# Will this change to a Trainium2 kernel pass its check?

The kernel runs 3 model parts in a row (pythia1b, helium, granmoe) on the 8 cores of one Trainium2 chip. It is written with Tile and Bass and kept as a source tree under src/, which a build step joins into one file. The check builds it, runs it in the instruction-level simulator with the race detector on, and compares the outputs with a reference. The source before the change passes.

## The change

~~~diff
--- a/src/common/exchange.py
+++ b/src/common/exchange.py
@@ -12,11 +12,6 @@
         self.slot += 1
         inc = self.cc.remote_dma_broadcast_einops(dst, src, remote_sem=sem, **pattern)
         self.cc.wait_inc(sem, inc, acquire=[dst])
-    def probe(self, dst, src):
-        sem = self.cc.sems[self.slot]
-        self.slot += 1
-        inc = self.cc.remote_dma_broadcast_einops(dst, src, remote_sem=sem, repeat="R p t -> S p R t")
-        self.cc.wait_inc(sem, inc, acquire=[dst], block_collective=True)
     def scatter_parts(self, dst, src):
         self.send(dst, src, rearrange="R p S t -> S p R t")
     def gather_tiles(self, dst, src):
--- a/src/common/rms.py
+++ b/src/common/rms.py
@@ -6,10 +6,11 @@
     for i, sq in enumerate(squares):
         inst = nc.tensor.matmul(out, lhsT=k.use(k.ones)[:], rhs=sq, start=first and i == 0, stop=last and i == len(squares) - 1)
     return k.pe.up(inst)
-def inverse_root(k, bank, done, sums, out, features, eps):
+def inverse_root(k, bank, done, sums, out, features, eps, then):
     nc = k.nc
     wait(nc.scalar, done)
     bank.free = k.act.up(nc.scalar.activation(out=out, in_=sums, func=ACT.Sqrt, bias=eps, scale=1.0 / features))
+    nc.scalar.preload_act_table(then)
     wait(nc.vector, bank.free)
     return k.dve.up(nc.vector.reciprocal(out=out, in_=out))
 
--- a/src/granmoe/norm.py
+++ b/src/granmoe/norm.py
@@ -5,6 +5,7 @@
 from src.helium.config import LAST
 def rows(k, s):
     nc, p, he = k.nc, k.gr, k.he
+    nc.scalar.preload_act_table(ACT.Sqrt)
     bank = k.banks.next(s)
     wait(nc.tensor, bank.free)
     out = bank.f[:, 0:K * ROWS]
@@ -27,7 +28,7 @@
     p = k.gr
     bank = k.banks.next(s)
     summed = rms.add_squares(k, bank.f[:, 0:ROWS], [p.sq[:, c, :] for c in range(K)], True, True, bank.free, squared)
-    there = rms.inverse_root(k, bank, summed, bank.f[:, 0:ROWS], p.root[:], 128 * K, k.use(k.eps)[:, 0:1])
+    there = rms.inverse_root(k, bank, summed, bank.f[:, 0:ROWS], p.root[:], 128 * K, k.use(k.eps)[:, 0:1], ACT.Exp)
     s.frees(summed, p.sq)
     s.frees(there, p.root)
     return there
--- a/src/helium/norm.py
+++ b/src/helium/norm.py
@@ -23,5 +23,5 @@
         read[c % 2] = rms.add_squares(k, bank.f[:, 0:ROWS], [p.sq[c % 2][:, i, :] for i in range(4)], c == 0, c == 3, there)
         yield None
     s.frees(read[1], *p.sq)
-    yield rms.inverse_root(k, bank, read[1], bank.f[:, 0:ROWS], p.root[:], 128 * K, k.use(k.eps)[:, 0:1])
+    yield rms.inverse_root(k, bank, read[1], bank.f[:, 0:ROWS], p.root[:], 128 * K, k.use(k.eps)[:, 0:1], ACT.Silu)
 
--- a/src/pythia1b/scores.py
+++ b/src/pythia1b/scores.py
@@ -1,4 +1,5 @@
 from src.common import softmax
+from src.common.names import ACT
 from src.common.order import wait
 from src.pythia1b.config import HEAD_TILES, Q
 def tile(k, s, i):
@@ -15,6 +16,7 @@
     return done, there
 def emit(k, s):
     p = k.py
+    k.nc.scalar.preload_act_table(ACT.Exp)
     for i in (2, 3, 0, 1):
         done, there = tile(k, s, i)
         k.mark["p", i], k.mark["scores"] = there, done
--- a/src/schedule.py
+++ b/src/schedule.py
@@ -1,8 +1,8 @@
 from src.common import rows, setup
 from src.common.exchange import Exchange
 from src.common.kernel import Kernel
+from src.common.names import ACT
 from src.common.order import Section, wait
-from src.common.names import BF
 from src.granmoe import keys, load as granmoe_load, mix as granmoe_mix, norm as granmoe_norm, output, project as granmoe_project
 from src.granmoe import rotation, scores as granmoe_scores
 from src.granmoe.plan import Plan as GranmoePlan
@@ -19,8 +19,7 @@
     targets = [*k.py.recv[LATE], *k.py.recv[EARLY], *k.py.y, k.he.last_recv, k.gr.recv, k.he.all_rows, k.py.all_rows[EARLY]]
     drams = [k.he.recv_dram[:, :, :, :], k.py.all_rows[LATE][:, :, :]]
     with tc.manual_schedule():
-        k.pd = [k.nc.dram_tensor(f"probe{i}", [128, 8, 2], BF) for i in range(3)]
-        k.x = Exchange(k, [t[:] for t in targets] + drams + [t[:, :, :] for t in k.pd], 15)
+        k.x = Exchange(k, [t[:] for t in targets] + drams, 14)
         first_rows(k)
         attention_and_late_rows(k)
         late_exchange(k)
@@ -32,7 +31,6 @@
 def first_rows(k):
     weights = load.weights(k)
     setup.early(k)
-    k.x.probe(k.pd[0][:, :, :], k.ones[:, 0:2])
     with Section(k) as s:
         load.rows(k, s)
         k.stream.batch(s, k.small[0], k.vectors[0].loads(), k.nc.scalar)
@@ -42,21 +40,20 @@
     load.residual(k)
     project.emit(k)
     rotation.emit(k)
-    k.x.probe(k.pd[1][:, :, :], k.py.v[:, 0, 0:2])
 def attention_and_late_rows(k):
     p = k.py
     with Section(k) as s:
         k.stream.run(s, helium_load.gate_up(k, 0))
         scores.emit(k, s)
-        up.tiles(k, s, LATE, (0, 1))
+        up.tiles(k, s, LATE, (0, 1, 2))
         mix.turn(k, s, LATE)
-        up.tiles(k, s, LATE, (2,))
+        up.tiles(k, s, LATE, (3,))
         mix.values(k, s, LATE)
-        up.tiles(k, s, LATE, (3,))
+        up.tiles(k, s, LATE, (4,))
         mix.turn(k, s, EARLY)
-        up.tiles(k, s, LATE, (4,))
+        up.tiles(k, s, LATE, (5,))
         mix.values(k, s, EARLY)
-        up.tiles(k, s, LATE, (5, 6, 7))
+        up.tiles(k, s, LATE, (6, 7))
         s.frees(k.mark["scores"], p.q, p.k)
     with Section(k) as s:
         tables.residual(k, s)
@@ -74,13 +71,15 @@
         fold.tile(k, s, LATE, 1)
     k.x.gather_tiles(p.y[1][:], p.own[LATE][1][:])
     with Section(k) as s:
-        up.tiles(k, s, EARLY, (3, 4, 5, 6, 7))
+        up.tiles(k, s, EARLY, (3, 4))
+        wait(k.nc.sync, k.mark["hid", EARLY, 4])
+        k.stream.run(s, helium_load.gate_up(k, 1))
+        up.tiles(k, s, EARLY, (5, 6, 7))
         rows.turn(k, s, p.own[LATE], p.rows[LATE])
+        k.nc.scalar.preload_act_table(ACT.Sqrt)
 def helium(k):
     with Section(k) as s:
         gains = helium_norm.gains(k, s)
-        wait(k.nc.sync, gains[8])
-        k.stream.run(s, helium_load.gate_up(k, 1))
         gate.emit(k, s, gains, helium_norm.squares(k, s), range(4))
     with Section(k) as s:
         gate.emit(k, s, None, None, range(4, 7))
~~~

## Review

Nothing has been printed yet beyond the change itself, which removes two probes, reorders up.tiles against mix, and moves the load gate_up 1 earlier. Which sections, waits and loads does src/schedule.py set around these places?

~~~text
$ cat -n src/schedule.py | sed -n '1,80p'
1	from src.common import rows, setup
2	from src.common.exchange import Exchange
3	from src.common.kernel import Kernel
4	from src.common.order import Section, wait
5	from src.common.names import BF
6	from src.granmoe import keys, load as granmoe_load, mix as granmoe_mix, norm as granmoe_norm, output, project as granmoe_project
7	from src.granmoe import rotation, scores as granmoe_scores
8	from src.granmoe.plan import Plan as GranmoePlan
9	from src.helium import down as helium_down, fold as helium_fold, gate, load as helium_load, norm as helium_norm
10	from src.helium.plan import Plan as HeliumPlan
11	from src.pythia1b import down, fold, load, mix, norm, project, scores, tables, up
12	from src.pythia1b.config import EARLY, LATE
13	from src.pythia1b.plan import Plan as PythiaPlan
14	EVEN, ODD = range(0, 16, 2), range(1, 16, 2)
15	def run(tc, ins, outs):
16	    k = Kernel(tc, ins, outs)
17	    setup.place(k)
18	    k.py, k.he, k.gr = PythiaPlan(k), HeliumPlan(k), GranmoePlan(k)
19	    targets = [*k.py.recv[LATE], *k.py.recv[EARLY], *k.py.y, k.he.last_recv, k.gr.recv, k.he.all_rows, k.py.all_rows[EARLY]]
20	    drams = [k.he.recv_dram[:, :, :, :], k.py.all_rows[LATE][:, :, :]]
21	    with tc.manual_schedule():
22	        k.pd = [k.nc.dram_tensor(f"probe{i}", [128, 8, 2], BF) for i in range(3)]
23	        k.x = Exchange(k, [t[:] for t in targets] + drams + [t[:, :, :] for t in k.pd], 15)
24	        first_rows(k)
25	        attention_and_late_rows(k)
26	        late_exchange(k)
27	        helium(k)
28	        granmoe(k)
29	        ends(k)
30	        k.x.close()
31	    k.arena.close()
32	def first_rows(k):
33	    weights = load.weights(k)
34	    setup.early(k)
35	    k.x.probe(k.pd[0][:, :, :], k.ones[:, 0:2])
36	    with Section(k) as s:
37	        load.rows(k, s)
38	        k.stream.batch(s, k.small[0], k.vectors[0].loads(), k.nc.scalar)
39	        k.stream.batch(s, k.small[1], k.vectors[1].loads() + load.angles(k) + granmoe_load.angles(k), k.nc.sync)
40	        k.stream.run(s, weights)
41	        norm.emit(k, s)
42	    load.residual(k)
43	    project.emit(k)
44	    rotation.emit(k)
45	    k.x.probe(k.pd[1][:, :, :], k.py.v[:, 0, 0:2])
46	def attention_and_late_rows(k):
47	    p = k.py
48	    with Section(k) as s:
49	        k.stream.run(s, helium_load.gate_up(k, 0))
50	        scores.emit(k, s)
51	        up.tiles(k, s, LATE, (0, 1))
52	        mix.turn(k, s, LATE)
53	        up.tiles(k, s, LATE, (2,))
54	        mix.values(k, s, LATE)
55	        up.tiles(k, s, LATE, (3,))
56	        mix.turn(k, s, EARLY)
57	        up.tiles(k, s, LATE, (4,))
58	        mix.values(k, s, EARLY)
59	        up.tiles(k, s, LATE, (5, 6, 7))
60	        s.frees(k.mark["scores"], p.q, p.k)
61	    with Section(k) as s:
62	        tables.residual(k, s)
63	    for j, which in enumerate((EVEN, ODD)):
64	        with Section(k) as s:
65	            down.tiles(k, s, LATE, which)
66	        k.x.scatter_parts(p.recv[LATE][j][:], p.part[LATE][j][:])
67	def late_exchange(k):
68	    p = k.py
69	    with Section(k) as s:
70	        up.tiles(k, s, EARLY, (0, 1, 2))
71	        fold.tile(k, s, LATE, 0)
72	    k.x.gather_tiles(p.y[0][:], p.own[LATE][0][:])
73	    with Section(k) as s:
74	        fold.tile(k, s, LATE, 1)
75	    k.x.gather_tiles(p.y[1][:], p.own[LATE][1][:])
76	    with Section(k) as s:
77	        up.tiles(k, s, EARLY, (3, 4, 5, 6, 7))
78	        rows.turn(k, s, p.own[LATE], p.rows[LATE])
79	def helium(k):
80	    with Section(k) as s:
~~~

src/schedule.py showed two probe calls at lines 35 and 45 and the up.tiles order at lines 51 to 59; the rest of helium, granmoe and ends is unread. Which sends, waits and loads follow from line 79 on?

~~~text
$ cat -n src/schedule.py | sed -n '79,150p'
79	def helium(k):
80	    with Section(k) as s:
81	        gains = helium_norm.gains(k, s)
82	        wait(k.nc.sync, gains[8])
83	        k.stream.run(s, helium_load.gate_up(k, 1))
84	        gate.emit(k, s, gains, helium_norm.squares(k, s), range(4))
85	    with Section(k) as s:
86	        gate.emit(k, s, None, None, range(4, 7))
87	        keys.pad(k, s)
88	        k.stream.run(s, helium_load.down(k))
89	        k.stream.run(s, granmoe_load.cache(k, "k"))
90	        k.stream.run(s, granmoe_load.projections(k))
91	        k.stream.run(s, granmoe_load.cache(k, "v"))
92	        k.stream.run(s, granmoe_load.output(k))
93	    with Section(k) as s:
94	        helium_down.tiles(k, s, range(8))
95	    k.x.send(k.he.last_recv[:], k.he.last[:], repeat="R p d t -> S p R d t")
96	    with Section(k) as s:
97	        helium_down.tiles(k, s, range(8, 16))
98	        output.zeros(k, s)
99	    k.x.send(k.he.recv_dram[:, :, :, :], k.he.part[:], rearrange="R p (S a) t -> S p R a t")
100	def granmoe(k):
101	    p = k.py
102	    k.x.gather_rows(p.all_rows[LATE][:, :, :], p.rows[LATE][:])
103	    with Section(k) as s:
104	        down.tiles(k, s, EARLY, EVEN)
105	    k.x.scatter_parts(p.recv[EARLY][0][:], p.part[EARLY][0][:])
106	    with Section(k) as s:
107	        mark = k.stream.load(s, k.he.recv, k.he.recv[:], k.he.recv_dram[:, :, :, :])
108	        s.frees(mark, k.he.recv_dram)
109	        keys.pairs(k, s, range(12))
110	        down.tiles(k, s, EARLY, ODD[:3])
111	        h, squared = granmoe_norm.rows(k, s)
112	        down.tiles(k, s, EARLY, ODD[3:4])
113	        root = granmoe_norm.root(k, s, squared)
114	        there = granmoe_project.emit(k, s, h, root)
115	        down.tiles(k, s, EARLY, ODD[4:5])
116	        new = granmoe_project.turn(k, s, there)
117	        down.tiles(k, s, EARLY, ODD[5:6])
118	        there = granmoe_scores.emit(k, s)
119	        down.tiles(k, s, EARLY, ODD[6:8])
120	    k.x.scatter_parts(p.recv[EARLY][1][:], p.part[EARLY][1][:])
121	    with Section(k) as s:
122	        there = granmoe_mix.turn(k, s, there)
123	        marks = [helium_fold.tile(k, s, 0)]
124	        there = granmoe_mix.values(k, s, there, new)
125	        marks.append(helium_fold.tile(k, s, 1))
126	        output.project(k, s, there)
127	    k.x.send(k.gr.recv[:], k.gr.part[:], repeat="R p n -> S p R n")
128	    with Section(k) as s:
129	        rows.turn(k, s, k.he.own, k.he.rows, *marks)
130	    k.x.gather_rows(k.he.all_rows[:], k.he.rows[:])
131	    rows.store(k, k.nc.sync, p.all_rows[LATE], k.outs[0], 192)
132	def ends(k):
133	    p = k.py
134	    with Section(k) as s:
135	        fold.tile(k, s, EARLY, 0)
136	    with Section(k) as s:
137	        there = fold.tile(k, s, EARLY, 1)
138	        rows.turn(k, s, p.own[EARLY], p.rows[EARLY], there)
139	    k.x.gather_rows(p.all_rows[EARLY][:], p.rows[EARLY][:])
140	    with Section(k) as s:
141	        output.finish(k, s)
142	    k.nc.scalar.dma_start(out=k.outs[2][:, :], in_=k.gr.rows[:])
143	    rows.store(k, k.nc.sync, k.he.all_rows, k.outs[1], 0)
144	    rows.store(k, k.nc.sync, p.all_rows[EARLY], k.outs[0], 0)
~~~

The earlier lines of src/schedule.py passed 15 to Exchange, which the change turns into 14. How does src/common/exchange.py use that number, the slots and the semaphores, and what does the probe pass to its wait?

~~~text
$ cat -n src/common/exchange.py | sed -n '1,50p'
1	ALL = [list(range(8))]
2	class Exchange:
3	    def __init__(self, k, targets, slots):
4	        self.k = k
5	        self.guard = k.tc.collective(replica_groups=ALL, shared_outs=targets, sems=slots)
6	        self.cc = self.guard.__enter__()
7	        self.slot = 0
8	    def close(self):
9	        self.guard.__exit__(None, None, None)
10	    def send(self, dst, src, **pattern):
11	        sem = self.cc.sems[self.slot]
12	        self.slot += 1
13	        inc = self.cc.remote_dma_broadcast_einops(dst, src, remote_sem=sem, **pattern)
14	        self.cc.wait_inc(sem, inc, acquire=[dst])
15	    def probe(self, dst, src):
16	        sem = self.cc.sems[self.slot]
17	        self.slot += 1
18	        inc = self.cc.remote_dma_broadcast_einops(dst, src, remote_sem=sem, repeat="R p t -> S p R t")
19	        self.cc.wait_inc(sem, inc, acquire=[dst], block_collective=True)
20	    def scatter_parts(self, dst, src):
21	        self.send(dst, src, rearrange="R p S t -> S p R t")
22	    def gather_tiles(self, dst, src):
23	        self.send(dst, src, repeat="R p t -> S p R t")
24	    def gather_rows(self, dst, src):
25	        self.send(dst, src, repeat="R p t f -> S p t (R f)")
~~~

The wait that the change adds uses k.mark at the key hid, EARLY, 4, and nothing printed shows who sets that key. Where in src/ are the marks, the activation table preloads and inverse_root used?

~~~text
$ grep -rnE 'mark\[|preload_act_table|inverse_root|\.mark' src
src/schedule.py:60:        s.frees(k.mark["scores"], p.q, p.k)
src/common/setup.py:14:    nc.scalar.preload_act_table(ACT.Sqrt)
src/common/rms.py:9:def inverse_root(k, bank, done, sums, out, features, eps):
src/common/kernel.py:15:        self.mark = {}
src/pythia1b/mix.py:13:    done = transpose.into(k, bank, pairs, Q, k.mark["p", 2 * half], k.mark["p", 2 * half + 1])
src/pythia1b/mix.py:22:    k.mark["pt", half] = there
src/pythia1b/mix.py:28:        done = matmul.group(k, bank, bank.f[:, 0:HALF], pairs, k.mark["pt", half])
src/pythia1b/mix.py:30:    k.mark["mix", half] = there
src/pythia1b/norm.py:5:    wait(k.nc.vector, k.mark["x", i])
src/pythia1b/norm.py:6:    k.mark["stats"] = k.dve.up(k.nc.vector.bn_stats(out=k.py.stats[:, i, c, :], in_=k.py.x[i][:, 512 * c:512 * c + 512]))
src/pythia1b/norm.py:9:    m = k.dve.up(nc.vector.bn_aggr(out=p.mv[:, i, 0:2], in_=p.stats[:, i]), after=k.mark["stats"])
src/pythia1b/up.py:12:    k.mark["hid", half, f] = bank.free
src/pythia1b/scores.py:20:        k.mark["p", i], k.mark["scores"] = there, done
src/pythia1b/load.py:7:        k.mark["x", i] = k.stream.batch(s, k.small[2 + i], [(p.x[i], p.x[i][:], x[i * P:(i + 1) * P, :])], k.nc.scalar)
src/pythia1b/rotary.py:9:    wait(nc.vector, there, k.mark.get("turned"))
src/pythia1b/rotary.py:13:    k.mark["turned"] = k.dve.up(nc.vector.tensor_tensor(out=t[0:64, 0, :], in0=p.turn[:, 0, :], in1=p.turn[:, 1, :], op=ALU.add), after=bank.free)
src/pythia1b/rotary.py:14:    return k.mark["turned"]
src/granmoe/mix.py:25:    wait(nc.vector, done, k.mark["mix0"])
src/granmoe/norm.py:30:    there = rms.inverse_root(k, bank, summed, bank.f[:, 0:ROWS], p.root[:], 128 * K, k.use(k.eps)[:, 0:1])
src/granmoe/output.py:7:    k.mark["qb0"] = k.dve.up(nc.vector.memset(p.qb[:], 0.0))
src/granmoe/output.py:8:    k.mark["mix0"] = k.dve.up(nc.vector.memset(p.mix[:], 0.0))
src/granmoe/output.py:9:    s.frees(k.mark["qb0"], p.qb)
src/granmoe/output.py:10:    s.frees(k.mark["mix0"], p.mix)
src/granmoe/project.py:34:        wait(engine, done, k.mark["qb0"])
src/helium/norm.py:26:    yield rms.inverse_root(k, bank, read[1], bank.f[:, 0:ROWS], p.root[:], 128 * K, k.use(k.eps)[:, 0:1])
src/helium/gate.py:15:    wait(nc.vector, up, root, k.mark.get(("g", f % 2)))
src/helium/gate.py:22:    k.mark["g", f % 2] = there
src/helium/gate.py:35:            k.mark["root"] = next(squares)
src/helium/gate.py:36:        finish(k, s, bank, f, up, k.mark["root"])
~~~

The marks are listed: src/pythia1b/up.py line 12 sets the hid key as bank.free. src/schedule.py has 12 sends, and src/common/exchange.py takes one slot for each send and probe. Hazards to settle: memory under the exchange targets, the gate_up 1 buffers, activation tables, PSUM banks. Which tensors lie at which offsets and phases in src/pythia1b/plan.py, named by the import in src/schedule.py line 13, its exchange targets included?

~~~text
$ grep -rnE 'place\(|dram_tensor|self\.[a-z_]+ = ' src/pythia1b/plan.py
6:        self.w_k = a("early", 0, "w_k", [P, K, 256], BF, (0, 2))
7:        self.w_q = a("early", 8192, "w_q", [P, K, 256], BF, (0, 2))
8:        self.w_v = a("early", 16384, "w_v", [P, K, 256], BF, (0, 2))
9:        self.x = [a("early", 24576 + 4096 * i, f"x{i}", [P, 2048], BF, (0, 1)) for i in range(3)]
10:        self.xt = a("early", 36864, "xt", [P, K, ROWS], BF, (1, 2))
11:        self.ha = a("early", 49152, "ha", [P, K, ROWS], BF, (1, 2))
12:        self.hm = a("hm", 0, "hm", [P, K, ROWS], BF, (1, 6))
13:        self.w_o = a("mlp", 0, "w_o", [P, 2, 2048], BF, (0, 9))
14:        self.w_up = [a("mlp", 8192 * (1 + i), f"w_up{i}", [P, 4, 1024], BF, (0, 6)) for i in range(4)]
15:        self.w_down = [a("mlp", 8192 * (5 + i), f"w_down{i}", [P, 2, 2048], BF, (0, 9)) for i in range(4)]
16:        self.stats = a("att", 5376, "stats", [P, 3, 4, 6], F32, (1, 1))
17:        self.mv = a("att", 5664, "mv", [P, 3, 5], F32, (1, 1))
18:        self.soft = a("const", 1536, "soft", [Q, 4, 4], F32, (3, 4))
19:        self.bias = a("const", 1600, "bias_od", [P, 2], F32, (0, 10))
20:        self.xc = a("att", 0, "xc", [P, 3, 256], BF, (1, 6))
21:        self.angles = [a("att", 1536 + 384 * i, f"angles{i}", [P, 3, 64], BF, (0, 1)) for i in range(2)]
22:        self.xct = a("att", 2304, "xct", [P, 2, ROWS], BF, (0, 10))
23:        self.cos = a("att", 3840, "cos", [64, ROWS], BF, (0, 2))
24:        self.sin = a("att", 4608, "sin", [64, ROWS], BF, (0, 2))
25:        self.k = a("att", 5376, "k", [P, 2, ROWS], BF, (2, 4))
26:        self.q = a("att", 6912, "q", [P, 2, ROWS], BF, (2, 4))
27:        self.v = a("att", 8448, "v", [P, 3, 256], BF, (2, 4))
28:        self.turn = a("att", 9984, "turn", [64, 2, ROWS], F32, (2, 2))
29:        self.p = [a("att", 9984 + 768 * i, f"p{i}", [Q, ROWS], BF, (3, 4)) for i in range(4)]
30:        self.pt = [a("att", 3840, "pt_early", [P, 2, HALF], BF, (4, 4)), a("att", 13056, "pt_late", [P, 3, HALF], BF, (4, 4))]
31:        self.mix = [a("att", 1536, "mix_early", [P, 2, HALF], BF, (4, 9)), a("att", 4608, "mix_late", [P, 2, HALF], BF, (4, 5))]
32:        self.hid = [[a("hid", 3072 * (1 - h) + 384 * f, f"hid{h}{f}", [P, HALF], BF, (4, 5) if h else (6, 9)) for f in range(FF_TILES)] for h in range(2)]
33:        self.part = [[a("part", 3072 * j, f"part{h}{j}", [P, 8, HALF], BF, (5, 6) if h else (9, 10)) for j in range(2)] for h in range(2)]
34:        self.recv = [None, [a("late", 3072 * j, f"recv1{j}", [P, 8, HALF], BF, (0, 6)) for j in range(2)]]
36:        self.y = [a("late", 6144 + 3072 * j, f"y{j}", [P, 8, HALF], BF, (0, 9)) for j in range(2)]
37:        self.own = [[a("small", 6144 + 768 * (1 - h) + 384 * j, f"own{h}{j}", [P, HALF], BF, (5, 10)) for j in range(2)] for h in range(2)]
38:        self.rows = [a("small", 8448 + 1024 * (1 - h), f"rows{h}", [Q, 2, 256], BF, (6, 10)) for h in range(2)]
39:        self.all_rows = [a("early", 32768, "all_rows0", [Q, 2, 2048], BF, (9, 10)), k.nc.dram_tensor("y0_rows1", [Q, 2, 2048], BF)]
~~~

src/pythia1b/plan.py puts w_up at mlp 8192 onward until phase 6. Where do the helium tensors lie?

~~~text
$ grep -rnE 'a\(|dram|\bself\.|return|lambda' src/helium/plan.py
6:        self.w_gate = [a("early", at, f"w_gate{i}", [P, K, PARTS[i][1]], BF, (3, 7)) for i, at in enumerate((0, 32768))]
7:        self.w_up = [a("early", at, f"h_w_up{i}", [P, K, PARTS[i][1]], BF, (3, 7)) for i, at in enumerate((16384, 44544))]
8:        self.w_down = [a("mlp", 8192 * (1 + i), f"h_w_down{i}", [P, 2, 2048], BF, (7, 8)) for i in range(3)]
9:        self.w_down.append(a("mlp", 32768, "h_w_down3", [P, 1, 2048], BF, (7, 8)))
10:        self.g = [a("early", 56320 + 768 * i, f"g{i}", [P, ROWS], F32, (7, 7)) for i in range(2)]
11:        self.u = [a("early", 57856 + 768 * i, f"u{i}", [P, ROWS], F32, (7, 7)) for i in range(2)]
12:        self.root = a("early", 59392, "root", [P, ROWS], F32, (7, 7))
13:        self.sq = [a("hm", 9216 + 1536 * i, f"sq{i}", [P, 4, ROWS], BF, (7, 7)) for i in range(2)]
14:        self.h = [a("part", 6144 + 3072 * j, f"h{j}", [P, 8, ROWS], BF, (7, 7)) for j in range(2)]
15:        self.hid = [a("hid", 384 * f, f"h_hid{f}", [P, ROWS], BF, (7, 8)) for f in range(len(FF))]
16:        self.part = a("part", 6144, "h_part", [P, 16, ROWS], BF, (8, 9))
17:        self.recv = a("early", 8192, "h_recv", [P, 8, 2, ROWS], BF, (9, 10))
18:        self.recv_dram = k.nc.dram_tensor("h_recv_dram", [P, 8, 2, ROWS], BF)
19:        self.last = a("small", 11520, "last_part", [P, 8, 24], BF, (8, 9))
20:        self.last_recv = a("small", 0, "last_recv", [P, 8, 8, 24], BF, (0, 9))
21:        self.own = [a("small", 7680 + 384 * j, f"h_own{j}", [P, ROWS], BF, (9, 10)) for j in range(2)]
22:        self.rows = a("small", 10496, "h_rows", [96, 2, 256], BF, (9, 10))
23:        self.all_rows = a("early", 24576, "h_all_rows", [96, 2, 2048], BF, (9, 10))
~~~

The change moves helium_load.gate_up with argument 1 ahead of EARLY tiles 5 to 7, and nothing printed shows its targets. Which tensors does src/helium/load.py, named by the import in src/schedule.py line 9, write?

~~~text
$ cat -n src/helium/load.py | sed -n '1,50p'
1	from src.common.names import P
2	from src.helium.config import PARTS
3	def tiles(ap):
4	    return ap.rearrange("(k p) n -> p k n", p=P)
5	def gate_up(k, part):
6	    first, n = PARTS[part]
7	    loads = []
8	    for t, name in ((k.he.w_gate[part], "helium_w_gate"), (k.he.w_up[part], "helium_w_up")):
9	        src = tiles(k.ins[name][:, first:first + n])
10	        loads += [(t, t[:, c:c + 8, :], src[:, c:c + 8, :]) for c in (0, 8)]
11	    return loads
12	def down(k):
13	    p, w = k.he, k.ins["helium_w_down"]
14	    loads = [(p.w_down[i], p.w_down[i][:], tiles(w[256 * i:256 * i + 256, :])) for i in range(3)]
15	    return loads + [(p.w_down[3], p.w_down[3][0:112, 0, :], w[768:880, :])]
~~~

src/pythia1b/up.py line 12 sets the hid mark to bank.free by the earlier grep. Which weights and tensors does each up tile read, and what does the mark prove?

~~~text
$ cat -n src/pythia1b/up.py | sed -n '1,40p'
1	from src.common.names import ACT, P
2	from src.common.order import wait
3	from src.common import matmul
4	from src.pythia1b.config import HALF, K, columns
5	def tile(k, s, half, f):
6	    nc, p = k.nc, k.py
7	    bank = k.banks.next(s)
8	    pairs = [(p.w_up[c // 4][:, c % 4, f * P:(f + 1) * P], p.hm[:, c, columns(half)]) for c in range(K)]
9	    done = matmul.group(k, bank, bank.f[:, 0:HALF], pairs)
10	    wait(nc.scalar, done)
11	    bank.free = k.act.up(nc.scalar.activation(out=p.hid[half][f][:], in_=bank.f[:, 0:HALF], func=ACT.Gelu_apprx_tanh, bias=k.col("pythia1b_b_up", f), scale=1.0))
12	    k.mark["hid", half, f] = bank.free
13	    s.frees(bank.free, p.hid[half][f])
14	    s.frees(done, p.hm, *p.w_up)
15	def tiles(k, s, half, which):
16	    for f in which:
17	        tile(k, s, half, f)
~~~

src/helium/load.py writes the gate_up 1 weights at early 32768 and 44544, apart from w_up in mlp that src/pythia1b/up.py reads. The change drops the old wait on gains[8] and edits the end of src/helium/norm.py. What do gains and squares read and write?

~~~text
$ cat -n src/helium/norm.py | sed -n '1,40p'
1	from src.common import rms
2	from src.common.names import ACT
3	from src.common.order import wait
4	from src.helium.config import EPS, K, ROWS
5	def gains(k, s):
6	    nc, p, marks = k.nc, k.he, []
7	    for j in range(2):
8	        for r in range(8):
9	            marks.append(k.dve.up(nc.vector.tensor_scalar_mul(p.h[j][:, r, :], k.py.y[j][:, r, :], k.col("helium_g_m", 2 * r + j))))
10	        s.frees(marks[-1], k.py.y[j])
11	    return marks
12	def squares(k, s):
13	    nc, p = k.nc, k.he
14	    bank = k.banks.next(s)
15	    read = [None, None]
16	    for c in range(4):
17	        j, r = divmod(4 * c, 8)
18	        wait(nc.scalar, read[c % 2])
19	        there = k.act.up(nc.scalar.activation(out=p.sq[c % 2][:], in_=k.py.y[j][:, r:r + 4, :], func=ACT.Square))
20	        s.frees(there, k.py.y[j])
21	        if c == 0:
22	            wait(nc.tensor, bank.free)
23	        read[c % 2] = rms.add_squares(k, bank.f[:, 0:ROWS], [p.sq[c % 2][:, i, :] for i in range(4)], c == 0, c == 3, there)
24	        yield None
25	    s.frees(read[1], *p.sq)
26	    yield rms.inverse_root(k, bank, read[1], bank.f[:, 0:ROWS], p.root[:], 128 * K, k.use(k.eps)[:, 0:1])
~~~

The activation tables stay open. Also open: bank waits in the reordered attention. Which waits do matmul.group, transpose.into, evacuate and softmax issue in src/common?

~~~text
$ grep -rnE 'wait\(|\.up\(|bank\.free|preload' src/common
src/common/evacuate.py:4:    wait(engine, ready)
src/common/evacuate.py:6:        bank.free = k.act.up(engine.copy(out=out, in_=in_))
src/common/evacuate.py:8:        bank.free = k.dve.up(engine.tensor_copy(out=out, in_=in_))
src/common/evacuate.py:9:    return bank.free
src/common/evacuate.py:11:    wait(engine, ready)
src/common/evacuate.py:13:        bank.free = k.act.up(engine.activation(out=out, in_=in_, func=ACT.Identity, bias=column, scale=1.0))
src/common/evacuate.py:15:        bank.free = k.dve.up(engine.tensor_scalar_add(out, in_, column))
src/common/evacuate.py:16:    return bank.free
src/common/evacuate.py:19:    wait(nc.vector, ready)
src/common/evacuate.py:24:    bank.free = k.dve.up(inst)
src/common/evacuate.py:25:    return bank.free
src/common/evacuate.py:27:    wait(k.nc.vector, ready)
src/common/evacuate.py:28:    bank.free = k.dve.up(k.nc.vector.tensor_scalar(out=out, in0=in_, scalar1=column, scalar2=factor, op0=ALU.add, op1=ALU.mult))
src/common/evacuate.py:29:    return bank.free
src/common/transpose.py:4:    wait(nc.tensor, bank.free, *marks)
src/common/transpose.py:7:    return k.pe.up(inst)
src/common/stream.py:13:        wait(queue, self.last[i])
src/common/stream.py:14:        self.last[i] = self.lanes[i].up(queue.dma_start(out=dst, in_=src), by=16)
src/common/stream.py:19:            mark = count.up(queue.dma_start(out=dst, in_=src), by=16)
src/common/order.py:13:def wait(engine, *marks):
src/common/order.py:42:                if bank.free is not None and bank.free[1] > bank.free[0].entry:
src/common/order.py:43:                    self.frees(bank.free, bank.tensor)
src/common/setup.py:14:    nc.scalar.preload_act_table(ACT.Sqrt)
src/common/rms.py:5:    wait(nc.tensor, *marks)
src/common/rms.py:8:    return k.pe.up(inst)
src/common/rms.py:11:    wait(nc.scalar, done)
src/common/rms.py:12:    bank.free = k.act.up(nc.scalar.activation(out=out, in_=sums, func=ACT.Sqrt, bias=eps, scale=1.0 / features))
src/common/rms.py:13:    wait(nc.vector, bank.free)
src/common/rms.py:14:    return k.dve.up(nc.vector.reciprocal(out=out, in_=out))
src/common/matmul.py:4:    wait(nc.tensor, bank.free, *marks)
src/common/matmul.py:8:    return k.pe.up(inst)
src/common/softmax.py:5:    wait(nc.vector, ready)
src/common/softmax.py:7:        m = k.dve.up(nc.vector.reduce_max(out=stat[:, 0:1], in_=scores, axis=AX.X, negate=True))
src/common/softmax.py:9:        m = k.dve.up(nc.vector.reduce_max(out=stat[:, 3:4], in_=scores, axis=AX.X))
src/common/softmax.py:10:        m = k.dve.up(nc.vector.tensor_scalar_mul(stat[:, 0:1], stat[:, 3:4], -scale), after=m)
src/common/softmax.py:11:    wait(nc.scalar, m)
src/common/softmax.py:12:    bank.free = k.act.up(nc.scalar.activation(out=out, in_=scores, func=ACT.Exp, bias=stat[:, 0:1], scale=scale, accum_out=stat[:, 1:2]))
src/common/softmax.py:13:    wait(nc.vector, bank.free)
src/common/softmax.py:14:    m = k.dve.up(nc.vector.reciprocal(out=stat[:, 2:3], in_=stat[:, 1:2]))
src/common/softmax.py:15:    return k.dve.up(nc.vector.tensor_scalar_mul(out, out, stat[:, 2:3]), after=m)
~~~

Bank waits sit in src/common/transpose.py line 4 and src/common/matmul.py line 4. What do the pages say about table preloads?

~~~text
$ grep -rnE 'preload_act|ACT_TABLE|act table|activation table|REBASE|LoadActFuncSet|table load' docs
(library or docs, not printed)
~~~

The place of recv for EARLY in src/pythia1b/plan.py stayed cut off at line 35. Where does it lie?

~~~text
$ cat -n src/pythia1b/plan.py | sed -n '33,40p'
33	        self.part = [[a("part", 3072 * j, f"part{h}{j}", [P, 8, HALF], BF, (5, 6) if h else (9, 10)) for j in range(2)] for h in range(2)]
34	        self.recv = [None, [a("late", 3072 * j, f"recv1{j}", [P, 8, HALF], BF, (0, 6)) for j in range(2)]]
35	        self.recv[0] = [a("late", 3072 * j, f"recv0{j}", [P, 8, HALF], BF, (7, 10)) for j in range(2)]
36	        self.y = [a("late", 6144 + 3072 * j, f"y{j}", [P, 8, HALF], BF, (0, 9)) for j in range(2)]
37	        self.own = [[a("small", 6144 + 768 * (1 - h) + 384 * j, f"own{h}{j}", [P, HALF], BF, (5, 10)) for j in range(2)] for h in range(2)]
38	        self.rows = [a("small", 8448 + 1024 * (1 - h), f"rows{h}", [Q, 2, 256], BF, (6, 10)) for h in range(2)]
39	        self.all_rows = [a("early", 32768, "all_rows0", [Q, 2, 2048], BF, (9, 10)), k.nc.dram_tensor("y0_rows1", [Q, 2, 2048], BF)]
~~~

The pages showed that a function missing from the active table set gives wrong values without a fault, and src/pythia1b/plan.py line 35 puts recv0 at late 0 and 3072, phases 7 to 10, where recv1 lay until phase 6. No lines showed how preload_act_table acts inside a Section. Does the changed kernel pass the check?

## Verdict

1. The change drops two probe waits, issues gate_up 1 behind EARLY hid 4 instead of gains[8], reorders up tiles against mix, and adds table preloads.
2. Exchange slots: src/schedule.py holds 12 sends, each taking one slot, against 14 slots.
3. Early arrivals: the probes waited with block_collective (exchange.py line 19). The first targets, recv1 and y, own their late bytes from phase 0 (plan.py lines 34, 36). recv0 reuses recv1's bytes (plan.py line 35), but its sends follow gate.emit in the old order, which takes the gains (schedule.py line 84), and these need y from the peers (src/helium/norm.py line 9), likely sent after their folds. That the collective's entry holds the first send is likely, not read.
4. Moved load: w_gate1 and h_w_up1 lie in early from 32768 and 44544, phases 3 to 7; up tiles read w_up in mlp and hm. The hid mark is made in the same Section, before the wait; sync is held there until the scalar engine reaches it.
5. Reorder: transpose.py line 4 and matmul.py line 4 wait for bank.free; p and pt marks still precede their readers.
6. Tables: the heaviest risk is a preload leaving the wrong set before Gelu. For the Tile path, docs/trainium-docs/engines/03-scalar-engine.md line 162 has a compiler pass that normally sets a load ahead of each activation in need of one, so this likely costs time only; preload inside a Section stays open.
7. No hazard that was read fires.

Forecast: passes.

## The check

~~~text
tile_stack_pythia1b_helium_granmoe.py: 48 modules, 1294 lines
Relative error of output 0 in the simulator: 4.121e-03
Relative error of output 1 in the simulator: 4.894e-03
Relative error of output 2 in the simulator: 5.015e-03
1 passed
~~~

## What the pass rests on

The check passed with output errors near 4e-03 to 5e-03. The moved load is issued in one Section and read in a later one. What do the pages say about done= of tile_critical and tensors left out of it?

~~~text
$ grep -rnE 'done=|`done`' docs
(library or docs, not printed)
~~~

The pages pointed to docs/trainium-docs/programming-models/02-tile.md lines 135 to 160: a tensor under several counts ends when all are reached, and the drains stay, with a warning, where done= omits a tensor placed with alloc_sbuf_tensor_at or one written in the context. What is trusted to the kernel under done=?

~~~text
$ cat -n docs/trainium-docs/programming-models/02-tile.md | sed -n '133,172p'
(library or docs, not printed)
~~~

The pages put true values in done= on the kernel: a listed tensor has to be finished at its listed value. The moved load rests on the lane marks of src/common/stream.py line 15. What does the check report when w_gate1 and h_w_up1 carry the earlier hid mark instead?

The moved gate_up 1 load writes w_gate1 and h_w_up1 in one Section, and gate.emit reads them in a later one. No wait in the gate code covers that load; the lane mark given to s.frees in src/common/stream.py line 15 makes Tile hold the later reader until the DMA lands. With the hid EARLY 4 mark in its place, reached before the DMA starts, Tile regards both tensors as finished too soon. The tensor engine's matmuls for tiles 4 to 6 should then race with the DMA writes.

~~~diff
--- a/src/common/stream.py
+++ b/src/common/stream.py
@@ -12,7 +12,7 @@
         queue = queue or self.nc.sync
         wait(queue, self.last[i])
         self.last[i] = self.lanes[i].up(queue.dma_start(out=dst, in_=src), by=16)
-        s.frees(self.last[i], tensor)
+        s.frees(s.k.mark["hid", 0, 4] if tensor.name in ("w_gate1", "h_w_up1") else self.last[i], tensor)
         return self.last[i]
     def batch(self, s, count, loads, queue):
         for _, dst, src in loads:
~~~

Likely a data race: RaceCondition from the race detector between the DMA write of w_gate1 or h_w_up1 on the sync queue and the gate matmuls of the tensor engine in src/helium/gate.py.

~~~text
tile_stack_pythia1b_helium_granmoe.py: 48 modules, 1294 lines
Relative error of output 0 in the simulator: 4.121e-03
Relative error of output 1 in the simulator: 4.894e-03
Relative error of output 2 in the simulator: 5.015e-03
1 passed
~~~

The result did not show a failure: the check passed with the same errors, so either the names in the condition did not match or another wait covers the load. How does alloc_sbuf_tensor_at name its tensor?

~~~text
$ grep -rnE 'def alloc_sbuf_tensor_at|get_unique_name|unique_name\(|def next_name' lib/concourse/bass.py
(nothing)
~~~

The check's output alone does not explain the pass of the first try. Does the whole output of that run hold warnings or lines about w_gate1, names or drains?

~~~text
$ grep -rnE 'w_gate|w_up|drain|[Ww]arn|left out' check.log
3:INFO: coresim shared blob: 0.04GiB/core x 8 cores = 0.29GiB (poisoned at alloc) less 0.08GiB of inputs used in place; top mems: pythia1b_w_up=0.00GiB, pythia1b_w_down=0.00GiB, helium_w_up=0.00GiB, helium_w_gate=0.00GiB, helium_w_down=0.00GiB, pythia1b_x=0.00GiB, out_0=0.00GiB, pythia1b_w_v=0.00GiB; the run needs 0.2G
~~~

In which lines of the stub files is alloc_sbuf_tensor_at described, with its name argument?

~~~text
$ grep -rnE alloc_sbuf_tensor_at lib/concourse/bass_core_rust.pyi
(library or docs, not printed)
~~~

The line found in check.log did not explain the first pass, and the grep pointed only to bass_core_rust.pyi line 1303 for naming, so its reason stays open. In the reorder, src/pythia1b/mix.py line 13 alone hands the p marks to transpose.into. Does the check fail once those marks are taken away?

The change moves up tile LATE 2 ahead of mix.turn LATE, and order inside the Section comes from the kernel's own waits. The p marks passed in src/pythia1b/mix.py line 13 make the tensor engine wait for the vector engine's last scaling of the softmax rows (src/common/softmax.py line 15). More up work in between delays the transposes but proves nothing about that write. Without the marks, the transposes should read p2 and p3 with no order against the exponentials on the scalar engine and the scaling on the vector engine.

~~~diff
--- a/src/pythia1b/mix.py
+++ b/src/pythia1b/mix.py
@@ -10,7 +10,7 @@
         for j, n in key_tiles(half):
             at = (3 * h + j) * Q
             pairs.append((bank.b[0:n, at:at + Q], p.p[2 * half + h][:, P * j:P * j + n]))
-    done = transpose.into(k, bank, pairs, Q, k.mark["p", 2 * half], k.mark["p", 2 * half + 1])
+    done = transpose.into(k, bank, pairs, Q)
     src = bank.b[:, 0:6 * Q].rearrange("p (h j q) -> p j h q", h=2, j=3)
     dst = p.pt[half][:].rearrange("p j (h q) -> p j h q", h=2)
     if half == LATE:
~~~

A data race: RaceCondition between the tensor engine's transposes reading a p tile and the vector or scalar engine's write of it; a bad read of p is the less likely form.

~~~text
tile_stack_pythia1b_helium_granmoe.py: 48 modules, 1294 lines
E   concourse.bass_interp.WorkerRaceCondition: Worker process crashed during simulation: 1 (exit code 1), 2 (exit code 1), 3 (exit code 1), 4 (exit code 1), 5 (exit code 1), 6 (exit code 1), 7 (exit code 1), 8 (exit code 1)
E   Worker 1 raised bass_rust.RaceCondition: Single-core race (core 0)
E   READ(timed_kernel/p2_137) without proper synchronization with prior op WRITE(timed_kernel/p2_137) which is DVE instruction #75, but this READ is only synchronized with DVE instructions through #67.
E   Prior Instruction I-785 : DVE TensorScalarPtr wait:S[dve]>=66 out=[dt.bfloat16@timed_kernel/p2_137_set:[[384, 96], [1, 384]]] in=[dt.bfloat16@timed_kernel/p2_137_set:[[384, 96], [1, 384]], dt.float32@timed_kernel/soft_123_set+10:[[16, 96], [1, 1]]] op0=AluOpType.mult reverse0=False op1=AluOpType.bypass reverse1=False apply_transpose=False is_tensor_scalar_addr=False is_scalar_tensor_tensor=False is_tensor_tensor_scan=False negate_second_output=False  update:S[dve]++1 layer=timed_kernel
E   Current Instruction I-870 :  PE Matmult wait:S[act]>=18 out=[dt.bfloat16@bank5_set:[[1024, 128], [1, 96]]] in=[dt.bfloat16@timed_kernel/ident_94_set:[[128, 96], [1, 96]], dt.bfloat16@timed_kernel/p2_137_set:[[384, 96], [1, 128]]] start_tensor_calc=True stop_tensor_calc=True is_transpose=True tile_size=(128, 128) tile_position=(0, 0)  layer=timed_kernel
E   Prior WRITE AP: PhysicalAccessPattern(ap=[[384, 96], [1, 384]], offset=0, dtype=dt.bfloat16, dynamic_ap_info=None, memref='timed_kernel/p2_137', memsetref='timed_kernel/p2_137_set', shape_register=None, bass_ap=None)
E   Current READ AP: PhysicalAccessPattern(ap=[[384, 96], [1, 128]], offset=0, dtype=dt.bfloat16, dynamic_ap_info=None, memref='timed_kernel/p2_137', memsetref='timed_kernel/p2_137_set', shape_register=None, bass_ap=None)
E   Shadow view of prior WRITE:561
E   Shadow view of current READ:621
E   Prior Instruction Traceback:
E     File "test_sim_stack_pythia1b_helium_granmoe.py", line 1161, in test_tile_stack_pythia1b_helium_granmoe
E       _rtest()
E     File "test_sim_stack_pythia1b_helium_granmoe.py", line 867, in test_tile_stack_pythia1b_helium_granmoe
E       _ret = tile_stack_pythia1b_helium_granmoe_kernel(tc, ins, outs)
E     File "src/main.py:15, in tile_stack_pythia1b_helium_granmoe_kernel
E       schedule__run(tc, ins, outs)
E     File "src/schedule.py:24, in schedule__run
E       schedule__attention_and_late_rows(k)
E     File "src/schedule.py:47, in schedule__attention_and_late_rows
E       pythia1b_scores__emit(k, s)
E     File "src/pythia1b/scores.py:21, in pythia1b_scores__emit
E       done, there = pythia1b_scores__tile(k, s, i)
E     File "src/pythia1b/scores.py:14, in pythia1b_scores__tile
E       there = common_softmax__rows(k, bank, done, out, p.p[i][:, 0:keys], p.soft[:, i, :])
E     File "src/common/softmax.py:15, in common_softmax__rows
E       return k.dve.up(nc.vector.tensor_scalar_mul(out, out, stat[:, 2:3]), after=m)
E   Current Instruction Traceback:
E     File "test_sim_stack_pythia1b_helium_granmoe.py", line 1161, in test_tile_stack_pythia1b_helium_granmoe
E       _rtest()
E     File "test_sim_stack_pythia1b_helium_granmoe.py", line 867, in test_tile_stack_pythia1b_helium_granmoe
E       _ret = tile_stack_pythia1b_helium_granmoe_kernel(tc, ins, outs)
E     File "src/main.py:15, in tile_stack_pythia1b_helium_granmoe_kernel
E       schedule__run(tc, ins, outs)
E     File "src/schedule.py:24, in schedule__run
E       schedule__attention_and_late_rows(k)
E     File "src/schedule.py:49, in schedule__attention_and_late_rows
E       pythia1b_mix__turn(k, s, pythia1b_config__LATE)
E     File "src/pythia1b/mix.py:13, in pythia1b_mix__turn
E       done = common_transpose__into(k, bank, pairs, pythia1b_config__Q)
E     File "src/common/transpose.py:6, in common_transpose__into
E       inst = nc.tensor.transpose(out, in_, k.use(k.ident)[0:rows, 0:rows])
E   caused by RuntimeError: in instruction I-870: OpDebugInfo(OpDebugInfoData { op_name: None, tensorizer_id: None, filename: Some("tile_stack_pythia1b_helium_granmoe.py"), lineno: Some(208), bass_funcname: Some("common_transpose__into"), kernel_name: Some("test_tile_stack_pythia1b_helium_granmoe:timed_kernel"), 
E   (The other workers' errors are in this exception's `raised`, and on stderr.)
1 failed
~~~

## Why

src/pythia1b/mix.py line 13 hands the p marks to transpose.into, whose wait in src/common/transpose.py line 4 orders the tensor engine behind the scaling in src/common/softmax.py line 15. With the marks gone, the second try ended in RaceCondition: a PE transpose read p2 while synchronized with DVE only through #67, and the write was #75. The runs do not isolate what lets the dropped probes, table preloads or moved gate_up 1 load pass.

The first try forecast a race but passed: its condition compared tensor.name with bare w_gate1 and h_w_up1, yet the later report prints p2 as timed_kernel/p2_137, so it likely never matched.

Here the transposes held with the p marks, with up tile LATE 2 behind or ahead of mix.turn LATE, and one raced without them in the latter order.

Read before the verdict: src/schedule.py:1-80, src/schedule.py:79-150, src/common/exchange.py:1-50, src/helium/load.py:1-50, src/pythia1b/up.py:1-40, src/helium/norm.py:1-40, src/pythia1b/plan.py:33-40.
